# Will this change to a Trainium2 kernel pass its check?

The kernel runs 3 model parts in a row (beit, dsv2, gptneo) on the 8 cores of one Trainium2 chip. It is written with Tile and Bass and kept as a source tree under src/, which a build step joins into one file. The check builds it, runs it in the instruction-level simulator with the race detector on, and compares the outputs with a reference. The source before the change passes.

## The change

~~~diff
--- a/src/beit/attention.py
+++ b/src/beit/attention.py
@@ -26,6 +26,6 @@
     nc.tensor.wait_ge(s.dve, at[2])
     nc.tensor.wait_ge(s.act, at[1])
     at, left = attend(nc, arena, c, s, at, [512] * 8, scores, t.p, t.small[:, 8:40], (3, 7),
-                      lambda n: t.pt[:, n // 4, :, n % 4 * 128:n % 4 * 128 + 128], (0, 2, 4, 6), {0: (5, (2, 3)), 1: (8, (6, 7))}, mix, leave)
+                      lambda n: t.pt[:, n // 4, :, n % 4 * 128:n % 4 * 128 + 128], (0, 1, 2, 4, 5, 6), {0: (5, (2, 3)), 1: (8, (6, 7))}, mix, leave)
     return at
 
--- a/src/beit/loads.py
+++ b/src/beit/loads.py
@@ -11,5 +11,9 @@
     for name, w, key in (("wq", t.wq, "w_q"), ("wk", t.wk, "w_k"), ("wv", t.wv, "w_v"), ("wo", t.wo, "w_o"),
                          ("wup", t.wup, "w_up"), ("wdn", t.wdn, "w_down")):
         out["beit." + name] = (w[:], tiles(ins["beit_" + key][:, :]))
+    out |= {"beit.bob": (t.bob[:], ins["beit_b_o"][:].partition_broadcast(64)),
+            "beit.lsa": (t.lsa[:], ins["beit_ls_a"][:].partition_broadcast(64))}
     return out
+def own_rows(t, ins, pid):
+    return {"beit.xown": (t.xown[:], ins["beit_x"][bass.ds(pid * 64, 64), :])}
 
--- a/src/beit/norm_in.py
+++ b/src/beit/norm_in.py
@@ -1,8 +1,8 @@
 from concourse import mybir
-from src.common import consts
 from src.common.consts import first_column
 from src.common.order import NUMBER
 from src.common.sems import RING
+from src.common.warm import warm
 ALU = mybir.AluOpType
 ACT = mybir.ActivationFunctionType
 ON_ACT = (2, 3, 6, 7)
@@ -35,20 +35,16 @@
             turn = nc.tensor.transpose(out, t.h[:, i, k * 128:(k + 1) * 128], c.eye[:])
             if i == 3 and k % 2:
                 turn.then_inc(s.pe, 1)
-        if i == 2:
-            consts.turn_columns(nc, arena, c, s, "a", 7)
-    nc.vector.wait_ge(s.pe, 1)
-    consts.keep_columns(nc, arena, c, s, "a", 7)
-    nc.scalar.wait_ge(s.dve, 10)
-    nc.vector.wait_ge(s.dve, 10)
+        if i < 3:
+            warm(nc, arena, c, 6, 4)
     for k in range(8):
         src = arena.bank16(k // 2)[:, (k % 2) * 512:(k % 2 + 1) * 512]
         gain, bias = c.cols_a[:, g + k:g + k + 1], c.cols_a[:, b + k:b + k + 1]
         if k in ON_ACT:
-            nc.scalar.wait_ge(s.pe, 2 + k // 2)
+            nc.scalar.wait_ge(s.pe, 1 + k // 2)
             nc.scalar.activation(t.hT[:, k, :], src, ACT.Identity, bias=bias, scale=gain).then_inc(s.act, 1)
         else:
-            nc.vector.wait_ge(s.pe, 2 + k // 2)
+            nc.vector.wait_ge(s.pe, 1 + k // 2)
             nc.vector.tensor_scalar(t.hT[:, k, :], src, gain, bias, ALU.mult, ALU.add).then_inc(s.dve, 1)
-    return 5, 15, 14, 3
+    return 4, 15, 13, 3
 
--- a/src/beit/out_proj.py
+++ b/src/beit/out_proj.py
@@ -1,18 +1,13 @@
-import concourse.bass as bass
 from concourse import mybir
 from src.common.consts import first_column
 from src.common.order import NUMBER
 from src.common.sems import RING
 ALU = mybir.AluOpType
 ACT = mybir.ActivationFunctionType
-def load(nc, t, ins):
-    pid = nc.gpsimd.partition_id()
-    nc.gpsimd.dma_start(t.bob[:], ins["beit_b_o"][:].partition_broadcast(64))
-    nc.gpsimd.dma_start(t.lsa[:], ins["beit_ls_a"][:].partition_broadcast(64))
-    nc.gpsimd.dma_start(t.xown[:], ins["beit_x"][bass.ds(pid * 64, 64), :])
-    return pid
 def residual(nc, c, t, s):
     bd, ls = first_column("beit_b_down"), first_column("beit_ls_m")
+    for load in (NUMBER["beit.xown"], NUMBER["beit.bob"], NUMBER["beit.lsa"]):
+        nc.gpsimd.wait_ge(s.ring[load % RING], 16 * (load // RING + 1))
     nc.gpsimd.tensor_tensor(t.xres[:], t.bob[:], t.lsa[:], ALU.mult).then_inc(s.pool, 1)
     nc.gpsimd.wait_ge(s.pool, 1)
     nc.gpsimd.tensor_tensor(t.xres[:], t.xres[:], t.xown[:], ALU.add).then_inc(s.pool, 1)
--- a/src/beit/qkv.py
+++ b/src/beit/qkv.py
@@ -1,7 +1,7 @@
 from concourse import mybir
 from src.beit import config
 from src.beit.norm_in import ON_ACT
-from src.common.consts import first_column, keep_columns, turn_columns
+from src.common.consts import first_column
 from src.common.order import NUMBER
 from src.common.sems import RING
 ALU = mybir.AluOpType
@@ -35,8 +35,5 @@
     mm.then_inc(s.pe, 1)
     nc.scalar.wait_ge(s.pe, pe + 3)
     nc.scalar.copy(t.v[:, :, :], arena.bank(6).rearrange("p (r e) -> p r e", r=4)).then_inc(s.act, 1)
-    turn_columns(nc, arena, c, s, "b", 7)
-    nc.vector.wait_ge(s.pe, pe + 4)
-    keep_columns(nc, arena, c, s, "b", 7)
-    return pe + 4, act + 2, dve + 2, pool
+    return pe + 3, act + 2, dve + 1, pool
 
--- a/src/beit/stages.py
+++ b/src/beit/stages.py
@@ -1,31 +1,38 @@
 from src.beit import attention as mix
-from src.beit import finish, mlp, norm_in, out_proj, qkv
+from src.beit import finish, loads, mlp, norm_in, out_proj, qkv
 from src.common import consts
 from src.common.exchange import EVERY, gather, scatter
 from src.common.sems import settle
+from src.common.warm import warm
+from src.dsv2 import loads as dsv2_loads
 from src.dsv2 import weights
 def flat(x):
     return x[:].rearrange("p r k c -> p r (k c)")
 def start(k):
-    nc, c, t = k.nc, k.c, k.b
-    nc.scalar.preload_act_table_set("natural_log_exp_and_others")
-    consts.load_columns(nc, c, k.ins, "a", nc.scalar)
+    nc, c, s, t = k.nc, k.c, k.s, k.b
     done = {}
     with k.tc.tile_critical(name="loads_in", done=done):
         k.load(done, "beit.x0", "beit.hank1", [t.x, t.wq, t.wk, t.wv, t.hank])
-    consts.load_columns(nc, c, k.ins, "b", nc.sync)
+    consts.build(nc, c)
+    done = {}
+    with k.tc.tile_critical(name="columns", done=done):
+        nc.scalar.preload_act_table_set("natural_log_exp_and_others")
+        consts.load_columns(nc, c, s, k.ins)
+        at = consts.turn_columns(nc, k.arena, c, s)
+        done[(s.dve, at[2])] = [c.cols_a[:], c.cols_b[:]]
+        at = weights.diagonals(nc, c, k.d, s, at)
+        warm(nc, k.arena, c, 5, 12)
+        settle(done, s, at, [c.rows_a, c.rows_b, c.eye, c.ones, k.d.diag, *[k.arena.banks[i] for i in (5, 6, 7)]])
+    pid = nc.sync.partition_id()
+    k.loads |= loads.own_rows(t, k.ins, pid) | dsv2_loads.own_rows(k.d, k.ins, pid)
     done = {}
     with k.tc.tile_critical(name="loads_out", done=done):
-        k.load(done, "beit.wo", "dsv2.wkvr1", [t.wo, k.d.wqr, k.d.wkvr])
-    consts.build(nc, c)
+        k.load(done, "beit.xown", "dsv2.gates", [t.xown, t.bob, t.lsa, t.wo, k.d.wqr, k.d.wkvr, k.d.cs, k.d.kcs, k.d.gates])
 def residual(k):
-    nc, tc, c, s, t = k.nc, k.tc, k.c, k.s, k.b
-    pid = out_proj.load(nc, t, k.ins)
-    done = {}
-    with tc.tile_critical(name="beit_res", done=done):
-        at = out_proj.residual(nc, c, t, s)
+    c, s, t, done = k.c, k.s, k.b, {}
+    with k.tc.tile_critical(name="beit_res", done=done):
+        at = out_proj.residual(k.nc, c, t, s)
         settle(done, s, at, [t.xres, t.bob, t.lsa, t.xown, t.bls, c.cols_a])
-    return pid
 def attention(k):
     nc, tc, arena, c, s, t = k.nc, k.tc, k.arena, k.c, k.s, k.b
     done = {}
@@ -34,7 +41,7 @@
         at = qkv.run(nc, arena, c, t, s, at)
         at = mix.run(nc, arena, c, t, s, at)
         settle(done, s, at, [t.x, t.h, t.hT, t.stats, t.aggr, t.small, t.wq, t.wk, t.wv, t.qT, t.kT, t.v, t.p, t.pt, t.mixT, t.hank,
-                             c.eye, c.flip, c.rows_a, c.rows_b, c.cols_a, c.cols_b, c.eps6, *arena.banks])
+                             c.eye, c.flip, c.ones, c.cols_a, c.eps6, *arena.banks])
 def feed_forward(k):
     nc, tc, arena, c, s, t = k.nc, k.tc, k.arena, k.c, k.s, k.b
     land = [t.mixr, t.hall0, t.hall1, t.yall0, t.yall1, t.yall2, t.yall3]
@@ -43,7 +50,8 @@
         done = {}
         with tc.tile_critical(name="beit_out", done=done):
             nc.sync.wait_ge(s.pe, 1)
-            k.load(done, "dsv2.wkvr2", "beit.wup", [k.d.wkvr, t.wup])
+            k.load(done, "dsv2.wkvr2", "beit.wdn", [k.d.wkvr, t.wup, t.wdn])
+            warm(nc, arena, c, 4, 8)
             at = out_proj.project(nc, arena, t, s)
             at = weights.fold_query(nc, arena, c, k.d, s, at, range(4))
             at = out_proj.norm(nc, arena, c, t, s, at)
@@ -51,7 +59,7 @@
             done[(s.dve, at[2])] = [t.hs1[:]]
             at = out_proj.turn_residual(nc, arena, c, t, s, at)
             settle(done, s, at, [t.mixr, t.wo, t.lsa, t.xres, t.x1, t.stats, t.aggr, t.small, t.hn, t.x1bT, t.bls, k.d.diag, k.d.wqr, k.d.wqc,
-                                 c.eye, c.eye32, c.cols_a, c.eps6, *arena.banks])
+                                 c.eye, c.eye32, c.ones, c.cols_a, c.eps6, *arena.banks])
         for p in range(2):
             gather(cc, 1 + p, flat((t.hall0, t.hall1)[p]), (t.hs0, t.hs1)[p][:].rearrange("p k c -> p (k c)"))
         done = {}
@@ -64,7 +72,7 @@
         done = {}
         with tc.tile_critical(name="beit_mlp", done=done):
             nc.sync.wait_ge(s.pe, 1)
-            k.load(done, "beit.wdn", "dsv2.wo", [t.wdn, k.d.lift, k.d.wo])
+            k.load(done, "dsv2.lift", "dsv2.wg0", [k.d.lift, k.d.wo, k.d.wg])
             at = mlp.up(nc, arena, c, t, s)
             done[(s.pe, at[0])] = [t.wup[:], t.hall0[:], t.hall1[:]]
             at = mlp.down(nc, arena, t, s, at)
@@ -73,19 +81,20 @@
             settle(done, s, at, [t.wdn, t.hid, c.cols_a, *arena.banks])
         for p in range(4):
             scatter(cc, 3 + p, flat((t.yall0, t.yall1, t.yall2, t.yall3)[p]), flat((t.ysrc0, t.ysrc1, t.ysrc2, t.ysrc3)[p]))
-        nc.scalar.preload_act_table_set("natural_log_exp_and_others")
         done = {}
         with tc.tile_critical(name="beit_end", done=done):
+            nc.scalar.preload_act_table_set("natural_log_exp_and_others")
             at = finish.run(nc, arena, c, t, s)
             done[(s.dve, at[2] - 1)] = [t.h00[:]]
             settle(done, s, at, [t.yall0, t.yall1, t.yall2, t.yall3, t.y0T, t.x1bT, t.sq, t.rinv, t.h01, c.eye, c.ones, c.cols_a, c.eps6,
                                  *[arena.banks[i] for i in (1, 2, 4, 5, 6)]])
+def rows(k):
+    t, s, done = k.b, k.s, {}
+    with k.tc.tile_critical(name="beit_rows", done=done):
+        at = finish.natural(k.nc, k.arena, k.c, t, s)
+        settle(done, s, at, [t.y0T, t.y0, k.c.eye, k.arena.banks[3]])
 def output(k, cc, n):
-    nc, t, s = k.nc, k.b, k.s
-    done = {}
-    with k.tc.tile_critical(name="beit_rows", done=done):
-        at = finish.natural(nc, k.arena, k.c, t, s)
-        settle(done, s, at, [t.y0T, t.y0, k.c.eye, k.arena.banks[3]])
+    nc, t = k.nc, k.b
     gather(cc, n, k.rows0[:, :], t.y0[:], "R p c -> S (R p) c")
     nc.sync.dma_start(k.outs[0][:, :], k.rows0[:, :])
 
--- a/src/common/consts.py
+++ b/src/common/consts.py
@@ -40,17 +40,18 @@
     g.memset(c.eps5[:], 1e-5)
     g.memset(c.mask[:], 0.0)
     g.affine_select(c.mask[:], c.mask[:], [[-1, P]], ALU.is_ge, MASKED, base=0, channel_multiplier=1)
-def load_columns(nc, c, ins, group, engine):
-    rows, at = (c.rows_a if group == "a" else c.rows_b), 0
-    for key, n in COLUMNS[group]:
-        engine.dma_start(rows[at:at + n, :], ins[key][:].rearrange("(k p) -> k p", p=P))
-        at += n
-def turn_columns(nc, arena, c, s, group, bank):
-    n = sum(n for _, n in COLUMNS[group])
-    rows = c.rows_a if group == "a" else c.rows_b
-    nc.tensor.transpose(arena.bank16(bank)[:, 0:n], rows[0:n, :], c.eye[0:n, 0:n]).then_inc(s.pe, 1)
-def keep_columns(nc, arena, c, s, group, bank):
-    n = sum(n for _, n in COLUMNS[group])
-    cols = c.cols_a if group == "a" else c.cols_b
-    nc.vector.tensor_copy(cols[:, 0:n], arena.bank16(bank)[:, 0:n]).then_inc(s.dve, 1)
+def load_columns(nc, c, s, ins):
+    for group, rows, sem in (("a", c.rows_a, s.cols_a), ("b", c.rows_b, s.cols_b)):
+        at = 0
+        for key, n in COLUMNS[group]:
+            nc.scalar.dma_start(rows[at:at + n, :], ins[key][:].rearrange("(k p) -> k p", p=P)).then_inc(sem, 16)
+            at += n
+def turn_columns(nc, arena, c, s):
+    for i, (group, rows, cols, sem, bank) in enumerate((("a", c.rows_a, c.cols_a, s.cols_a, 7), ("b", c.rows_b, c.cols_b, s.cols_b, 6))):
+        n, out = sum(n for _, n in COLUMNS[group]), arena.bank16(bank)
+        nc.tensor.wait_ge(sem, 16 * len(COLUMNS[group]))
+        nc.tensor.transpose(out[:, 0:n], rows[0:n, :], c.eye[0:n, 0:n]).then_inc(s.pe, 1)
+        nc.vector.wait_ge(s.pe, i + 1)
+        nc.vector.tensor_copy(cols[:, 0:n], out[:, 0:n]).then_inc(s.dve, 1)
+    return 2, 0, 2, 0
 
--- a/src/common/order.py
+++ b/src/common/order.py
@@ -1,11 +1,12 @@
 ORDER = (
     "beit.x0", "beit.x1", "beit.x2", "beit.x3", "beit.wq", "beit.wk", "beit.wv", "beit.hank0", "beit.hank1",
-    "beit.wo", "dsv2.wqr", "dsv2.wkvr0", "dsv2.wkvr1",
-    "dsv2.wkvr2", "dsv2.wkvr3", "beit.wup",
-    "beit.wdn", "dsv2.lift", "dsv2.wo",
-    "gptneo.k0", "gptneo.k1", "dsv2.wg0", "dsv2.wu0",
+    "beit.xown", "beit.bob", "beit.lsa", "beit.wo", "dsv2.wqr", "dsv2.wkvr0", "dsv2.wkvr1",
+    "dsv2.cs0", "dsv2.cs1", "dsv2.cs2", "dsv2.cs3", "dsv2.kcs0", "dsv2.kcs1", "dsv2.kcs2", "dsv2.kcs3", "dsv2.gates",
+    "dsv2.wkvr2", "dsv2.wkvr3", "beit.wup", "beit.wdn",
+    "dsv2.lift", "dsv2.wo", "dsv2.wg0",
+    "gptneo.k0", "gptneo.k1", "dsv2.wu0",
     "dsv2.wg1", "dsv2.sg1", "dsv2.wu1", "dsv2.su1", "dsv2.wd0", "dsv2.wd1", "dsv2.wd2", "dsv2.wd3",
-    "gptneo.wq", "gptneo.wk", "gptneo.wv", "gptneo.v0", "gptneo.v1", "gptneo.wo",
+    "gptneo.wq", "gptneo.wk", "gptneo.wv", "gptneo.v0", "gptneo.v1", "gptneo.wo", "gptneo.bo",
 )
 NUMBER = {name: n for n, name in enumerate(ORDER)}
 
--- a/src/common/sems.py
+++ b/src/common/sems.py
@@ -2,6 +2,7 @@
 class Sems:
     def __init__(self, tc):
         self.pe, self.act, self.dve, self.pool, self.sp = (tc.alloc_semaphore(n) for n in ("pe", "act", "dve", "pool", "sp"))
+        self.cols_a, self.cols_b = tc.alloc_semaphore("cols_a"), tc.alloc_semaphore("cols_b")
         self.ring = [tc.alloc_semaphore(f"ring{i}") for i in range(RING)]
 def settle(done, s, at, tensors):
     for sem, value in zip((s.pe, s.act, s.dve, s.pool), at):
--- /dev/null
+++ b/src/common/warm.py
@@ -0,0 +1,4 @@
+def warm(nc, arena, c, bank, n):
+    for _ in range(n):
+        nc.tensor.matmul(arena.bank(bank), c.ones[:], c.eye[:].unsqueeze(1).broadcast_to([128, 4, 128]), start=True, stop=True)
+
--- a/src/dsv2/loads.py
+++ b/src/dsv2/loads.py
@@ -1,3 +1,4 @@
+import concourse.bass as bass
 from src.dsv2.config import SPLIT
 def tiles(ap):
     return ap.rearrange("(k p) n -> p k n", p=128)
@@ -18,5 +19,12 @@
     out["dsv2.wd1"] = (t.wd[0:64, 5, :], down[0, 640:704, :])
     out["dsv2.wd2"] = (t.wd[64:128, 5, :], shared[0:64, :])
     out["dsv2.wd3"] = (t.wd[0:112, 6, :], shared[64:176, :])
+    for q in range(4):
+        table = ins["dsv2_cos" if q < 2 else "dsv2_sin"]
+        out[f"dsv2.cs{q}"] = (t.cs[:, :, q * 32:(q + 1) * 32], table[:, :].rearrange("(i p) c -> p i c", p=128))
+    out["dsv2.gates"] = (t.gates[:, 0, :], ins["dsv2_gates"][:, 0].partition_broadcast(128))
     return out
+def own_rows(t, ins, pid):
+    own = bass.ds((pid * 64 + 256) % 384, 64)
+    return {f"dsv2.kcs{q}": (t.kcs[:, q * 32:(q + 1) * 32], ins["dsv2_cos" if q < 2 else "dsv2_sin"][own, :]) for q in range(4)}
 
--- a/src/dsv2/stages.py
+++ b/src/dsv2/stages.py
@@ -2,16 +2,12 @@
 from src.beit import stages as beit
 from src.common.exchange import EVERY, gather, scatter
 from src.common.sems import settle
+from src.common.warm import warm
 from src.dsv2 import attention as mix
 from src.dsv2 import config, down as out_sums, experts as hidden, finish as total, latents, lift, out_proj, query, weights
 from src.gptneo import stages as gptneo
 def start(k):
     nc, c, s, t = k.nc, k.c, k.s, k.d
-    weights.load_tables(nc, t, k.ins)
-    done = {}
-    with k.tc.tile_critical(name="dsv2_diag", done=done):
-        at = weights.diagonals(nc, c, t, s)
-        settle(done, s, at, [t.diag, c.eye, c.cols_b])
     done = {}
     with k.tc.tile_critical(name="dsv2_tables", done=done):
         at = weights.tables(nc, k.arena, c, t, s, config.SCALE)
@@ -19,50 +15,54 @@
 def attention(k):
     nc, tc, arena, c, s, t, b = k.nc, k.tc, k.arena, k.c, k.s, k.d, k.b
     land = [t.hT0, t.hT1, t.resid, t.lat, t.mix0, t.mix1]
-    with tc.collective(replica_groups=EVERY, shared_outs=[x[:] for x in land] + [k.rows0[:, :]], sems=7) as cc:
+    with tc.collective(replica_groups=EVERY, shared_outs=[x[:] for x in land], sems=6) as cc:
         for n, (dst, src) in enumerate(((t.hT0, b.h00), (t.hT1, b.h01))):
             gather(cc, n, beit.flat(dst), src[:].rearrange("p k c -> p (k c)"))
         scatter(cc, 2, beit.flat(t.resid), b.y0T[:].rearrange("p d (s k) c -> p (d s) (k c)", k=2))
         done = {}
         with tc.tile_critical(name="dsv2_entry", done=done):
             at = latents.project(nc, arena, c, t, s, (b.h00, b.h01))
+            warm(nc, arena, c, 6, 6)
             query.first_half(nc, arena, t)
             at = latents.turn(nc, arena, c, t, s, at)
             done[(s.dve, at[2])] = [t.lsrc[:]]
             at = query.second_half(nc, arena, t, s, at)
             settle(done, s, at, [b.h00, b.h01, t.wkvc, t.wqc, t.latn, t.ktmp, t.krot, t.kcs, t.small, t.hT0, t.hT1, t.qn, t.qr, t.qtab,
-                                 c.eye, c.cols_b, c.eps6, *[arena.banks[i] for i in (0, 1, 2, 3, 4, 5, 7)]])
+                                 c.eye, c.ones, c.cols_b, c.eps6, *arena.banks])
         gather(cc, 3, beit.flat(t.lat), t.lsrc[:].rearrange("p k c -> p (k c)"))
-        beit.output(k, cc, 6)
+        beit.rows(k)
         done = {}
         with tc.tile_critical(name="dsv2_mix", done=done):
             nc.sync.wait_ge(s.pe, 1)
-            k.load(done, "gptneo.k0", "dsv2.wu0", [k.g.kp, t.wg, t.wu])
+            k.load(done, "gptneo.k0", "dsv2.wu0", [k.g.kp, t.wu])
+            warm(nc, arena, c, 0, 10)
             at = lift.run(nc, arena, t, s)
             at, first = mix.run(nc, arena, c, t, s, at)
             done[(s.act, first)] = [t.mixs0[:]]
             settle(done, s, at, [t.lat, t.latv, t.lift, t.kn, t.v, t.qn, t.qr, t.p, t.pt, t.small, t.mixs1, t.resid, t.residg,
-                                 c.eye, c.mask, c.cols_b, *arena.banks])
+                                 c.eye, c.ones, c.mask, c.cols_b, *arena.banks])
         for h, (dst, src) in enumerate(((t.mix0, t.mixs0), (t.mix1, t.mixs1))):
             gather(cc, 4 + h, dst[:], src[:])
 def experts(k):
     nc, tc, arena, c, s, t = k.nc, k.tc, k.arena, k.c, k.s, k.d
-    with tc.collective(replica_groups=EVERY, shared_outs=[x[:] for x in (t.xg0, t.xg1, t.ssall, t.x2all)], sems=4) as cc:
+    with tc.collective(replica_groups=EVERY, shared_outs=[x[:] for x in (t.xg0, t.xg1, t.ssall, t.x2all)] + [k.rows0[:, :]], sems=5) as cc:
         done = {}
         with tc.tile_critical(name="dsv2_out", done=done):
+            warm(nc, arena, c, 3, 14)
             at = out_proj.run(nc, arena, c, t, s)
             done.update({(s.dve, 1): [t.xgs0[:]], (s.dve, 4): [t.xgs1[:]], (s.dve, 5): [t.x2T[:]]})
-            settle(done, s, at, [t.wo, t.mix0, t.mix1, t.resid, t.residg, t.x2T, t.sq, t.ssrow, c.ones, c.cols_b,
-                                 *[arena.banks[i] for i in (0, 1, 2)]])
+            settle(done, s, at, [t.wo, t.mix0, t.mix1, t.resid, t.residg, t.x2T, t.sq, t.ssrow, c.ones, c.eye, c.cols_b,
+                                 *[arena.banks[i] for i in (0, 1, 2, 3)]])
         gather(cc, 0, t.xg0[:], t.xgs0[:])
         gather(cc, 1, t.xg1[:], t.xgs1[:])
         gather(cc, 2, t.ssall[:], t.ssrow[:], "R p c -> S (R p) c")
         gather(cc, 3, t.x2all[:], t.x2T[:, :, 368:384], "R p m c -> S p R m c")
+        beit.output(k, cc, 4)
     gptneo.keys(k)
     done = {}
     with tc.tile_critical(name="dsv2_up", done=done):
         nc.sync.wait_ge(s.pe, 1)
-        k.load(done, "dsv2.wg1", "gptneo.wo", [t.wg, t.wu, t.wd, k.g.wq, k.g.wk, k.g.wv, k.g.vp, k.g.wo])
+        k.load(done, "dsv2.wg1", "gptneo.bo", [t.wg, t.wu, t.wd, k.g.wq, k.g.wk, k.g.wv, k.g.vp, k.g.wo, k.g.bo])
         at = hidden.up(nc, arena, c, t, s)
         settle(done, s, at, [t.xg0, t.xg1, t.wg, t.wu, t.ssall, t.rst, t.rstg, t.gates, t.t1, t.t2, t.sil, t.hid, c.ones32, c.eps6,
                              *[arena.banks[i] for i in range(5)]])
@@ -79,20 +79,22 @@
         at = out_sums.last_tokens(nc, arena, t, s)
         settle(done, s, at, [t.hid, t.wd, t.y16s, *[arena.banks[i] for i in (4, 5, 6, 7)]])
     gather(cc, 0, t.y16all[:], t.y16s[:], "R p c -> S (R p) c")
-def down(k, cc, m):
+def down(k, m, receivers):
     nc, arena, s, t = k.nc, k.arena, k.s, k.d
     done = {}
     with k.tc.tile_critical(name=f"dsv2_down{m}", done=done):
-        at = out_sums.piece(nc, arena, t, s, m, range(8))
+        at = out_sums.piece(nc, arena, t, s, m, receivers)
         settle(done, s, at, [t.hid, t.wd, (t.ysrc0, t.ysrc1)[m], *[arena.banks[i] for i in range(4)]])
+def spread(k, cc, m):
+    t = k.d
     scatter(cc, 1 + m, (t.yall0, t.yall1)[m][:], (t.ysrc0, t.ysrc1)[m][:])
-def finish(k, cc):
+def finish(k, m):
     nc, arena, s, t = k.nc, k.arena, k.s, k.d
-    for m in range(2):
-        done = {}
-        with k.tc.tile_critical(name=f"dsv2_end{m}", done=done):
-            at = total.run(nc, arena, k.c, t, s, m)
-            settle(done, s, at, [(t.yall0, t.yall1)[m], t.x2T, t.y1T, t.y1n, k.c.eye, arena.banks[4 + m], arena.banks[6 + m]])
-    gather(cc, 3, k.rows1[:, :].rearrange("(a p) c -> p a c", p=128), t.y1n[:], "R p a c -> S p a (R c)")
-    nc.sync.dma_start(k.outs[1][:, :], k.rows1[:, :])
+    done = {}
+    with k.tc.tile_critical(name=f"dsv2_end{m}", done=done):
+        at = total.run(nc, arena, k.c, t, s, m)
+        settle(done, s, at, [(t.yall0, t.yall1)[m], t.x2T, t.y1T, t.y1n, k.c.eye, arena.banks[4 + m], arena.banks[6 + m]])
+def output(k, cc):
+    gather(cc, 3, k.rows1[:, :].rearrange("(a p) c -> p a c", p=128), k.d.y1n[:], "R p a c -> S p a (R c)")
+    k.nc.sync.dma_start(k.outs[1][:, :], k.rows1[:, :])
 
--- a/src/dsv2/weights.py
+++ b/src/dsv2/weights.py
@@ -1,24 +1,17 @@
-import concourse.bass as bass
 from concourse import mybir
 from src.common.consts import first_column
 from src.common.order import NUMBER
 from src.common.sems import RING
 ALU = mybir.AluOpType
 ACT = mybir.ActivationFunctionType
-def load_tables(nc, t, ins):
-    pid = nc.sync.partition_id()
-    own = bass.ds((pid * 64 + 256) % 384, 64)
-    for q in range(4):
-        src = ins["dsv2_cos" if q < 2 else "dsv2_sin"]
-        nc.sync.dma_start(t.cs[:, :, q * 32:(q + 1) * 32], src[:, :].rearrange("(i p) c -> p i c", p=128))
-        nc.sync.dma_start(t.kcs[:, q * 32:(q + 1) * 32], src[own, :])
-    nc.sync.dma_start(t.gates[:, 0, :], ins["dsv2_gates"][:, 0].partition_broadcast(128))
-def diagonals(nc, c, t, s):
+def diagonals(nc, c, t, s, at):
+    pe, act, dve, pool = at
     g = first_column("dsv2_g_a")
+    nc.vector.wait_ge(s.dve, dve)
     for k in range(16):
-        d = nc.gpsimd.tensor_scalar(t.diag[:, k, :], c.eye[:], c.cols_b[:, g + k:g + k + 1], None, ALU.mult)
-    d.then_inc(s.pool, 1)
-    return 0, 0, 0, 1
+        d = nc.vector.tensor_scalar(t.diag[:, k, :], c.eye[:], c.cols_b[:, g + k:g + k + 1], None, ALU.mult)
+    d.then_inc(s.dve, 1)
+    return pe, act, dve + 1, pool
 def fold_query(nc, arena, c, t, s, at, tiles):
     pe, act, dve, pool = at
     load = NUMBER["dsv2.wqr"]
@@ -57,6 +50,9 @@
     nc.gpsimd.tensor_copy(w[:, :, :, 224:256], w[:, :, :, 128:160]).then_inc(s.pool, 1)
     return pe, act, dve, pool + 1
 def tables(nc, arena, c, t, s, scale):
+    for name in ("cs0", "cs1", "cs2", "cs3", "kcs0", "kcs1", "kcs2", "kcs3", "gates"):
+        load = NUMBER["dsv2." + name]
+        nc.gpsimd.wait_ge(s.ring[load % RING], 16 * (load // RING + 1))
     nc.gpsimd.tensor_scalar(t.cs[:, :, 64:96], t.cs[:, :, 64:96], -1.0, None, ALU.mult).then_inc(s.pool, 1)
     nc.gpsimd.tensor_scalar(t.kcs[:, 64:96], t.kcs[:, 64:96], -1.0, None, ALU.mult)
     nc.gpsimd.tensor_copy(t.gates[0:64, 1, :], t.gates[0:64, 0, :]).then_inc(s.pool, 1)
--- a/src/gptneo/loads.py
+++ b/src/gptneo/loads.py
@@ -7,5 +7,6 @@
             out[f"gptneo.{name}{h}"] = (w[:, h, :, :], ins[key][:, h, :, :].rearrange("b s e -> s b e"))
     for name, w in (("wq", t.wq), ("wk", t.wk), ("wv", t.wv), ("wo", t.wo)):
         out["gptneo." + name] = (w[:], tiles(ins["gptneo_w_" + name[1]][:, :]))
+    out["gptneo.bo"] = (t.bo[:], ins["gptneo_b_o"][:].partition_broadcast(16))
     return out
 
--- a/src/gptneo/stages.py
+++ b/src/gptneo/stages.py
@@ -14,28 +14,33 @@
     with k.tc.tile_critical(name="gptneo_keys", done=done):
         at = weights.turn_keys(nc, arena, c, t, s)
         settle(done, s, at, [t.kp, c.eye, arena.banks[5], arena.banks[6]])
-def projections(k, pid):
+def normed(k):
     nc, tc, arena, c, s, t = k.nc, k.tc, k.arena, k.c, k.s, k.g
-    nc.gpsimd.dma_start(t.bo[:], k.ins["gptneo_b_o"][:].partition_broadcast(16))
     done = {}
     with tc.tile_critical(name="gptneo_norm", done=done):
+        nc.scalar.preload_act_table_set("natural_log_exp_and_others")
         at = norm.gathered(nc, arena, t, k.d, s)
         at = norm.run(nc, arena, c, t, s, at)
         settle(done, s, at, [k.d.y16all, k.d.x2all, t.sel, t.xT, t.sums, t.cen, t.sq, t.hT, c.ones32, c.cols_b, c.eps5,
                              *[arena.banks[i] for i in (4, 5, 6)]])
     done = {}
     with tc.tile_critical(name="gptneo_own", done=done):
-        at = out_proj.own_residual(nc, t, s, pid)
+        at = out_proj.own_residual(nc, t, s, k.pid)
         settle(done, s, at, [t.xT, t.xr])
+def projections(k):
+    nc, tc, arena, s, t = k.nc, k.tc, k.arena, k.s, k.g
+    done = {}
+    with tc.tile_critical(name="gptneo_qkv", done=done):
+        at = qkv.run(nc, arena, t, s)
+        settle(done, s, at, [t.wq, t.wk, t.wv, t.hT, t.qf, t.qb, t.prod, t.vn, *[arena.banks[i] for i in (4, 5, 6)]])
 def attention(k, cc):
     nc, tc, arena, c, s, t = k.nc, k.tc, k.arena, k.c, k.s, k.g
     done = {}
     with tc.tile_critical(name="gptneo_mix", done=done):
-        at = qkv.run(nc, arena, t, s)
-        at = mix.scores(nc, arena, c, t, s, at)
+        at = mix.scores(nc, arena, c, t, s, (0, 0, 0, 0))
         at = mix.softmax(nc, arena, c, t, s, at)
         at = mix.mix(nc, arena, c, t, s, at)
-        settle(done, s, at, [t.wq, t.wk, t.wv, t.hT, t.qf, t.qb, t.prod, t.vn, t.kp, t.vp, t.sT, t.small, t.p, t.diag, t.pT, t.mix,
+        settle(done, s, at, [t.qb, t.prod, t.vn, t.kp, t.vp, t.sT, t.small, t.p, t.diag, t.pT, t.mix,
                              c.eye, c.eye32, c.ones32, *[arena.banks[i] for i in (4, 5, 6, 7)]])
     gather(cc, 4, t.mixall[:], t.mix[:])
 def output(k, cc):
--- a/src/schedule.py
+++ b/src/schedule.py
@@ -16,6 +16,7 @@
         self.arena = Arena(tc.nc)
         self.c = Names(self.arena, consts.TABLE)
         self.s = Sems(tc)
+        self.pid = tc.nc.gpsimd.partition_id()
         self.b = Names(self.arena, beit_plan.TABLE)
         self.d = Names(self.arena, dsv2_plan.TABLE)
         self.g = Names(self.arena, gptneo_plan.TABLE)
@@ -29,7 +30,7 @@
     k = Kernel(tc, ins, outs)
     beit.start(k)
     beit.attention(k)
-    pid = beit.residual(k)
+    beit.residual(k)
     dsv2.start(k)
     gptneo.start(k)
     beit.feed_forward(k)
@@ -37,10 +38,16 @@
     dsv2.experts(k)
     with dsv2.sums(k) as cc:
         dsv2.last_tokens(k, cc)
-        dsv2.down(k, cc, 0)
-        gptneo.projections(k, pid)
-        dsv2.down(k, cc, 1)
+        dsv2.down(k, 0, range(8))
+        dsv2.spread(k, cc, 0)
+        gptneo.normed(k)
+        dsv2.down(k, 1, range(4))
+        gptneo.projections(k)
+        dsv2.finish(k, 0)
+        dsv2.down(k, 1, range(4, 8))
+        dsv2.spread(k, cc, 1)
         gptneo.attention(k, cc)
-        dsv2.finish(k, cc)
+        dsv2.finish(k, 1)
+        dsv2.output(k, cc)
         gptneo.output(k, cc)
 
~~~

## Review

The diff replaces direct queue loads by k.load, which takes names from k.loads, and stores k.pid in Kernel.__init__ of src/schedule.py. Its first hunk ends before the body of load. How does load issue the transfers of ORDER, and which semaphores do they count on?

~~~text
$ cat -n src/schedule.py | sed -n '1,60p'
1	from src.beit import stages as beit
2	from src.common import consts, stream
3	from src.common.arena import BF16, Arena, Names
4	from src.common.sems import Sems
5	from src.dsv2 import stages as dsv2
6	from src.dsv2 import loads as dsv2_loads
7	from src.dsv2 import plan as dsv2_plan
8	from src.beit import loads as beit_loads
9	from src.beit import plan as beit_plan
10	from src.gptneo import loads as gptneo_loads
11	from src.gptneo import plan as gptneo_plan
12	from src.gptneo import stages as gptneo
13	class Kernel:
14	    def __init__(self, tc, ins, outs):
15	        self.tc, self.nc, self.ins, self.outs = tc, tc.nc, ins, outs
16	        self.arena = Arena(tc.nc)
17	        self.c = Names(self.arena, consts.TABLE)
18	        self.s = Sems(tc)
19	        self.b = Names(self.arena, beit_plan.TABLE)
20	        self.d = Names(self.arena, dsv2_plan.TABLE)
21	        self.g = Names(self.arena, gptneo_plan.TABLE)
22	        self.rows0 = tc.nc.dram_tensor("y0_rows", [512, 1024], BF16)
23	        self.rows1 = tc.nc.dram_tensor("y1_rows", [384, 2048], BF16)
24	        self.loads = beit_loads.loads(self.b, ins) | dsv2_loads.loads(self.d, ins) | gptneo_loads.loads(self.g, ins)
25	    def load(self, done, first, last, tensors):
26	        stream.issue(self.nc, self.s, self.loads, first, last)
27	        done[(self.s.sp, 1)] = [x[:] for x in tensors]
28	def run(tc, ins, outs):
29	    k = Kernel(tc, ins, outs)
30	    beit.start(k)
31	    beit.attention(k)
32	    pid = beit.residual(k)
33	    dsv2.start(k)
34	    gptneo.start(k)
35	    beit.feed_forward(k)
36	    dsv2.attention(k)
37	    dsv2.experts(k)
38	    with dsv2.sums(k) as cc:
39	        dsv2.last_tokens(k, cc)
40	        dsv2.down(k, cc, 0)
41	        gptneo.projections(k, pid)
42	        dsv2.down(k, cc, 1)
43	        gptneo.attention(k, cc)
44	        dsv2.finish(k, cc)
45	        gptneo.output(k, cc)
~~~

Lines 25 to 27 answer: load calls stream.issue, which line 2 imports from src.common, and offers semaphore sp at 1 as the completion of all its tensors. How does stream.issue number transfers, wait for free ring entries and increment, and does it demand that names between first and last are contiguous in ORDER?

~~~text
$ cat -n src/common/stream.py | sed -n '1,40p'
1	from src.common.order import NUMBER, ORDER
2	from src.common.sems import RING
3	def issue(nc, s, loads, first, last):
4	    for n in range(NUMBER[first], NUMBER[last] + 1):
5	        dst, src = loads[ORDER[n]]
6	        if n >= RING:
7	            nc.sync.wait_ge(s.ring[n % RING], 16 * (n // RING))
8	        nc.sync.dma_start(dst, src).then_inc(s.ring[n % RING], 16)
9	    nc.sync.nop().then_inc(s.sp, 1)
~~~

Lines 4 to 9 of stream.py answer: transfers run contiguously in ORDER, each after its predecessor in the same ring entry, and sp rises after the issue rather than after completion, so sp at 1 alone does not show that a transfer has completed. The diff moves gptneo.bo onto this path; where is bo read, and which ring waits and RING value stand in src/?

~~~text
$ grep -rnE 's\.ring|RING =|t\.bo\b|load = NUMBER|NUMBER\["gptneo|g\.bo\b|NUMBER\[f' src
src/gptneo/stages.py:19:    nc.gpsimd.dma_start(t.bo[:], k.ins["gptneo_b_o"][:].partition_broadcast(16))
src/gptneo/stages.py:46:        settle(done, s, at, [t.mixall, t.wo, t.xr, t.bo, t.o, k.c.eye, arena.banks[5]])
src/gptneo/attention.py:46:    for load in (NUMBER["gptneo.v0"], NUMBER["gptneo.v1"]):
src/gptneo/attention.py:47:        nc.tensor.wait_ge(s.ring[load % RING], 16 * (load // RING + 1))
src/gptneo/weights.py:10:            load = NUMBER[f"gptneo.k{h}"]
src/gptneo/weights.py:11:            nc.tensor.wait_ge(s.ring[load % RING], 16 * (load // RING + 1))
src/gptneo/out_proj.py:11:    load = NUMBER["gptneo.wo"]
src/gptneo/out_proj.py:12:    nc.tensor.wait_ge(s.ring[load % RING], 16 * (load // RING + 1))
src/gptneo/out_proj.py:19:    nc.vector.tensor_tensor(t.o[:], out, t.bo[:], ALU.add).then_inc(s.dve, 1)
src/gptneo/qkv.py:9:        load = NUMBER["gptneo." + name]
src/gptneo/qkv.py:10:        nc.tensor.wait_ge(s.ring[load % RING], 16 * (load // RING + 1))
src/common/stream.py:4:    for n in range(NUMBER[first], NUMBER[last] + 1):
src/common/stream.py:7:            nc.sync.wait_ge(s.ring[n % RING], 16 * (n // RING))
src/common/stream.py:8:        nc.sync.dma_start(dst, src).then_inc(s.ring[n % RING], 16)
src/common/sems.py:1:RING = 24
src/beit/norm_in.py:13:        load = NUMBER[f"beit.x{i}"]
src/beit/norm_in.py:14:        nc.vector.wait_ge(s.ring[load % RING], 16 * (load // RING + 1))
src/beit/mlp.py:9:    load = NUMBER["beit.wup"]
src/beit/mlp.py:10:    nc.tensor.wait_ge(s.ring[load % RING], 16 * (load // RING + 1))
src/beit/mlp.py:24:    load = NUMBER["beit.wdn"]
src/beit/mlp.py:25:    nc.tensor.wait_ge(s.ring[load % RING], 16 * (load // RING + 1))
src/beit/attention.py:10:        nc.tensor.wait_ge(s.ring[n % RING], 16 * (n // RING + 1))
src/beit/out_proj.py:22:    load = NUMBER["beit.wo"]
src/beit/out_proj.py:23:    nc.tensor.wait_ge(s.ring[load % RING], 16 * (load // RING + 1))
src/beit/qkv.py:18:        nc.tensor.wait_ge(s.ring[n % RING], 16 * (n // RING + 1))
src/beit/qkv.py:31:    load = NUMBER["beit.wv"]
src/beit/qkv.py:32:    nc.tensor.wait_ge(s.ring[load % RING], 16 * (load // RING + 1))
src/dsv2/down.py:7:            load = NUMBER["dsv2." + part]
src/dsv2/down.py:8:            nc.tensor.wait_ge(s.ring[load % RING], 16 * (load // RING + 1))
src/dsv2/experts.py:10:        load = NUMBER["dsv2." + part]
src/dsv2/experts.py:11:        nc.tensor.wait_ge(s.ring[load % RING], 16 * (load // RING + 1))
src/dsv2/lift.py:6:    load = NUMBER["dsv2.lift"]
src/dsv2/lift.py:7:    nc.tensor.wait_ge(s.ring[load % RING], 16 * (load // RING + 1))
src/dsv2/weights.py:24:    load = NUMBER["dsv2.wqr"]
src/dsv2/weights.py:25:    nc.tensor.wait_ge(s.ring[load % RING], 16 * (load // RING + 1))
src/dsv2/weights.py:40:            load = NUMBER[f"dsv2.wkvr{part}"]
src/dsv2/weights.py:41:            nc.tensor.wait_ge(s.ring[load % RING], 16 * (load // RING + 1))
src/dsv2/out_proj.py:9:    load = NUMBER["dsv2.wo"]
src/dsv2/out_proj.py:10:    nc.tensor.wait_ge(s.ring[load % RING], 16 * (load // RING + 1))
~~~

The grep answers: bo is read at out_proj.py line 19 of src/gptneo, RING is 24, and no ring wait over the listed lines names gptneo.bo; lines 11 and 12 name gptneo.wo. Which engine and semaphores order that read, what precedes it, and could a neighbouring wait cover the transfer?

~~~text
$ cat -n src/gptneo/out_proj.py | sed -n '1,30p'
1	import concourse.bass as bass
2	from concourse import mybir
3	from src.common.order import NUMBER
4	from src.common.sems import RING
5	ALU = mybir.AluOpType
6	def own_residual(nc, t, s, pid):
7	    nc.gpsimd.tensor_copy(t.xr[:], t.xT[:, bass.ds(pid * 2, 2), :]).then_inc(s.pool, 1)
8	    return 0, 0, 0, 1
9	def run(nc, arena, c, t, s):
10	    out = arena.bank(5, 256, rows=16)
11	    load = NUMBER["gptneo.wo"]
12	    nc.tensor.wait_ge(s.ring[load % RING], 16 * (load // RING + 1))
13	    for k in range(16):
14	        mm = nc.tensor.matmul(out, t.mixall[:, k // 2, (k % 2) * 16:(k % 2) * 16 + 16], t.wo[:, k, :], start=k == 0, stop=k == 15)
15	        for m in range(2 if k == 0 else 0):
16	            nc.tensor.matmul(out[:, m * 128:(m + 1) * 128], t.xr[:, m, :], c.eye[:], start=False, stop=False)
17	    mm.then_inc(s.pe, 1)
18	    nc.vector.wait_ge(s.pe, 1)
19	    nc.vector.tensor_tensor(t.o[:], out, t.bo[:], ALU.add).then_inc(s.dve, 1)
20	    return 1, 0, 1, 0
~~~

The diff adds own_rows with bass.ds to src/beit/loads.py without showing an import of bass there, which would stop the build if it is absent. Which files of src/ import bass?

~~~text
$ grep -rnE 'concourse\.bass|import bass|clear|alloc_semaphore|preload_act|partition_id' src
src/gptneo/out_proj.py:1:import concourse.bass as bass
src/common/sems.py:4:        self.pe, self.act, self.dve, self.pool, self.sp = (tc.alloc_semaphore(n) for n in ("pe", "act", "dve", "pool", "sp"))
src/common/sems.py:5:        self.ring = [tc.alloc_semaphore(f"ring{i}") for i in range(RING)]
src/beit/stages.py:11:    nc.scalar.preload_act_table_set("natural_log_exp_and_others")
src/beit/stages.py:76:        nc.scalar.preload_act_table_set("natural_log_exp_and_others")
src/beit/out_proj.py:1:import concourse.bass as bass
src/beit/out_proj.py:9:    pid = nc.gpsimd.partition_id()
src/beit/loads.py:1:import concourse.bass as bass
src/dsv2/weights.py:1:import concourse.bass as bass
src/dsv2/weights.py:9:    pid = nc.sync.partition_id()
~~~

Lines 18 and 19 answer: vector reads bo after pe 1, and the tensor engine waited at line 12 for gptneo.wo alone. The other grep showed beit/loads.py imports bass at line 1. stream.py line 8 issues wo, then bo on the sync queue: do docs let two transfers of one queue complete in order?

~~~text
$ grep -rnE '[Qq]ueue.*(order|FIFO|complet|finish)|(order|FIFO|complet|finish).*[Qq]ueue|race detector|happens.before' docs
(library or docs, not printed)
~~~

The grep answers: 05-dma-engines.md lines 425 to 427 and 520 say that a DMA which reads what an earlier DMA wrote is not ordered behind it by a shared queue and has to be issued after a wait for the first one's completion semaphore. The load of bo sits in tile_critical with sp in done; what do docs say Tile waits for when a critical section ends or a reader follows, transfers included?

~~~text
$ grep -rnE 'tile_critical|done=' docs
(library or docs, not printed)
~~~

The grep points to 02-tile.md lines 118 to 160 for done and to line 86, which treats a transfer that signals only a kernel semaphore as a user Tile does not see. What do the rules from line 115 on make a later reader of bo wait for, when bo is listed under sp at 1?

~~~text
$ cat -n docs/trainium-docs/programming-models/02-tile.md | sed -n '116,166p'
(library or docs, not printed)
~~~

Lines 147 and 151 to 153 answer: with done=, later code that depends on the section's use of a listed tile waits for the listed value, here sp at 1. Separately, the diff moves cs, kcs, gates, diag and wg0 earlier. Which bytes does the plan that schedule.py line 7 imports give them, and with which neighbours?

~~~text
$ cat -n src/dsv2/plan.py | sed -n '1,80p'
1	from src.common.arena import BF16, F32
2	TABLE = {
3	    "dsv2.wqr": ("raw", 0, [128, 16, 384], BF16),
4	    "dsv2.wkvr": ("raw", 12288, [128, 16, 576], BF16),
5	    "dsv2.wqc": ("attn", 0, [128, 8, 512], BF16),
6	    "dsv2.wkvc": ("attn", 8192, [128, 8, 576], BF16),
7	    "dsv2.lift": ("attn", 17408, [128, 4, 512], BF16),
8	    "dsv2.wo": ("attn", 21504, [128, 16, 256], BF16),
9	    "dsv2.wg": ("gate", 0, [128, 16, 880], BF16),
10	    "dsv2.wu": ("up", 0, [128, 16, 880], BF16),
11	    "dsv2.wd": ("down", 0, [128, 7, 2048], BF16),
12	    "dsv2.diag": ("act", 2048, [128, 16, 128], BF16),
13	    "dsv2.qtab": ("const", 3200, [128, 384], F32),
14	    "dsv2.cs": ("const", 4736, [128, 3, 128], BF16),
15	    "dsv2.kcs": ("const", 5504, [64, 128], BF16),
16	    "dsv2.gates": ("const", 5760, [128, 2, 384], BF16),
17	    "dsv2.lsrc": ("const", 7296, [128, 5, 64], BF16),
18	    "dsv2.latn": ("const", 7936, [64, 512], BF16),
19	    "dsv2.krot": ("const", 8960, [64, 2, 64], BF16),
20	    "dsv2.ktmp": ("const", 9216, [64, 2, 64], F32),
21	    "dsv2.small": ("const", 9728, [128, 64], F32),
22	    "dsv2.hT0": ("early", 0, [128, 8, 4, 64], BF16),
23	    "dsv2.hT1": ("early", 4096, [128, 8, 4, 64], BF16),
24	    "dsv2.lat": ("early", 8192, [128, 8, 5, 64], BF16),
25	    "dsv2.mix0": ("early", 13312, [128, 8, 384], BF16),
26	    "dsv2.mix1": ("early", 19456, [128, 8, 384], BF16),
27	    "dsv2.resid": ("early", 25600, [128, 8, 2, 64], BF16),
28	    "dsv2.qn": ("early", 27648, [128, 2, 384], BF16),
29	    "dsv2.qr": ("early", 29184, [128, 2, 384], BF16),
30	    "dsv2.kn": ("early", 30720, [128, 2, 384], BF16),
31	    "dsv2.v": ("early", 32256, [128, 3, 256], BF16),
32	    "dsv2.pt": ("early", 33792, [128, 2, 3, 384], BF16),
33	    "dsv2.p": ("early", 38400, [128, 3, 384], BF16),
34	    "dsv2.latv": ("act", 2048, [128, 4, 384], BF16),
35	    "dsv2.mixs0": ("act", 5120, [128, 384], BF16),
36	    "dsv2.mixs1": ("act", 5888, [128, 384], BF16),
37	    "dsv2.x2T": ("raw", 24576, [128, 2, 384], F32),
38	    "dsv2.residg": ("act", 6656, [128, 2, 384], BF16),
39	    "dsv2.xgs0": ("act", 8192, [128, 384], BF16),
40	    "dsv2.xgs1": ("act", 8960, [128, 384], BF16),
41	    "dsv2.sq": ("act", 9728, [128, 2, 384], BF16),
42	    "dsv2.ssrow": ("act", 11264, [1, 384], F32),
43	    "dsv2.xg0": ("early", 0, [128, 8, 384], BF16),
44	    "dsv2.xg1": ("early", 6144, [128, 8, 384], BF16),
45	    "dsv2.x2all": ("early", 12288, [128, 8, 2, 16], F32),
46	    "dsv2.ssall": ("early", 40960, [8, 384], F32),
47	    "dsv2.rst": ("early", 27648, [128, 384], F32),
48	    "dsv2.rstg": ("early", 29184, [128, 2, 384], F32),
49	    "dsv2.t1": ("early", 32256, [128, 2, 384], F32),
50	    "dsv2.t2": ("early", 35328, [128, 2, 384], F32),
51	    "dsv2.sil": ("early", 38400, [128, 2, 384], BF16),
52	    "dsv2.hid": ("act", 0, [128, 7, 384], BF16),
53	    "dsv2.ysrc0": ("early", 13312, [128, 8, 384], BF16),
54	    "dsv2.ysrc1": ("early", 19456, [128, 8, 384], BF16),
55	    "dsv2.yall0": ("gate", 0, [128, 8, 384], BF16),
56	    "dsv2.yall1": ("gate", 6144, [128, 8, 384], BF16),
57	    "dsv2.y16all": ("gate", 12288, [128, 2048], BF16),
58	    "dsv2.y16s": ("gate", 20992, [16, 2048], BF16),
59	    "dsv2.y1T": ("gate", 25088, [128, 2, 384], BF16),
60	    "dsv2.y1n": ("gate", 26624, [128, 3, 256], BF16),
61	}
~~~

Lines 12, 14 to 16 place diag at act 2048 with 4096 bytes, and cs, kcs and gates at const 4736, 5504 and 5760. The diff writes diag before the first BEiT attention and reads it after. Which BEiT tiles, xown, bob, lsa and wdn included, lie in act, const and the regions of the early loads?

~~~text
$ cat -n src/beit/plan.py | sed -n '1,70p'
1	from src.common.arena import BF16, F32
2	TABLE = {
3	    "beit.wq": ("early", 0, [128, 8, 128], BF16),
4	    "beit.wk": ("early", 2048, [128, 8, 128], BF16),
5	    "beit.wv": ("early", 4096, [128, 8, 128], BF16),
6	    "beit.wo": ("early", 6144, [128, 8, 1024], BF16),
7	    "beit.wup": ("early", 22528, [128, 8, 512], BF16),
8	    "beit.wdn": ("early", 30720, [128, 4, 1024], BF16),
9	    "beit.hank": ("early", 38912, [128, 2, 896], BF16),
10	    "beit.x": ("down", 0, [128, 4, 1024], BF16),
11	    "beit.h": ("down", 8192, [128, 4, 1024], BF16),
12	    "beit.hT": ("down", 16384, [128, 8, 512], BF16),
13	    "beit.qT": ("down", 24576, [128, 512], BF16),
14	    "beit.kT": ("down", 25600, [128, 512], BF16),
15	    "beit.v": ("down", 26624, [128, 4, 128], BF16),
16	    "beit.mixT": ("down", 27648, [128, 512], BF16),
17	    "beit.pt": ("down", 8192, [128, 2, 4, 512], BF16),
18	    "beit.p": ("gate", 0, [128, 3, 512], BF16),
19	    "beit.x1": ("down", 16384, [64, 1024], F32),
20	    "beit.hn": ("down", 20480, [64, 1024], BF16),
21	    "beit.bob": ("up", 0, [64, 1024], BF16),
22	    "beit.xown": ("up", 2048, [64, 1024], BF16),
23	    "beit.lsa": ("up", 4096, [64, 1024], BF16),
24	    "beit.xres": ("up", 6144, [64, 1024], F32),
25	    "beit.hs0": ("act", 8192, [128, 4, 64], BF16),
26	    "beit.hs1": ("act", 8704, [128, 4, 64], BF16),
27	    "beit.x1bT": ("act", 9216, [128, 8, 64], F32),
28	    "beit.hall0": ("up", 10240, [128, 8, 4, 64], BF16),
29	    "beit.hall1": ("up", 14336, [128, 8, 4, 64], BF16),
30	    "beit.yall0": ("up", 18432, [128, 8, 2, 64], BF16),
31	    "beit.yall1": ("up", 20480, [128, 8, 2, 64], BF16),
32	    "beit.yall2": ("up", 22528, [128, 8, 2, 64], BF16),
33	    "beit.yall3": ("up", 24576, [128, 8, 2, 64], BF16),
34	    "beit.mixr": ("up", 26624, [128, 8, 64], BF16),
35	    "beit.ysrc0": ("down", 8192, [128, 8, 2, 64], BF16),
36	    "beit.ysrc1": ("down", 10240, [128, 8, 2, 64], BF16),
37	    "beit.ysrc2": ("down", 12288, [128, 8, 2, 64], BF16),
38	    "beit.ysrc3": ("down", 14336, [128, 8, 2, 64], BF16),
39	    "beit.hid": ("down", 24576, [128, 4, 512], BF16),
40	    "beit.y0T": ("act", 11264, [128, 2, 8, 64], BF16),
41	    "beit.h00": ("act", 8192, [128, 4, 64], BF16),
42	    "beit.h01": ("act", 8704, [128, 4, 64], BF16),
43	    "beit.y0": ("act", 0, [64, 1024], BF16),
44	    "beit.sq": ("act", 6656, [128, 512], BF16),
45	    "beit.rinv": ("act", 13312, [128, 64], F32),
46	    "beit.stats": ("act", 13568, [128, 4, 2, 6], F32),
47	    "beit.aggr": ("act", 13760, [128, 4, 2], F32),
48	    "beit.small": ("act", 13824, [128, 64], F32),
49	    "beit.bls": ("act", 14080, [128, 8], F32),
50	}
~~~

Lines 3 to 49 answer: act 2048 to 6144 meets y0, sq or any other listed BEiT tile nowhere, and wdn at early 30720 ends at hank's 38912. The diff also issues bo in dsv2_up rather than after last_tokens. Which region and offset does bo have, and does an earlier tile of dsv2 lie on it?

~~~text
$ grep -rnE '"gptneo\.' src/gptneo/plan.py
3:    "gptneo.wq": ("raw", 0, [128, 16, 256], BF16),
4:    "gptneo.wk": ("raw", 8192, [128, 16, 256], BF16),
5:    "gptneo.wv": ("raw", 16384, [128, 16, 256], BF16),
6:    "gptneo.kp": ("attn", 0, [128, 2, 16, 128], BF16),
7:    "gptneo.vp": ("attn", 8192, [128, 2, 16, 128], BF16),
8:    "gptneo.wo": ("attn", 16384, [128, 16, 256], BF16),
9:    "gptneo.bo": ("attn", 24576, [16, 256], BF16),
10:    "gptneo.sel": ("const", 9984, [128, 16], BF16),
11:    "gptneo.oall": ("gate", 16384, [16, 8, 256], BF16),
12:    "gptneo.mixall": ("gate", 20480, [128, 8, 32], BF16),
13:    "gptneo.xT": ("up", 0, [128, 16, 16], BF16),
14:    "gptneo.cen": ("up", 512, [128, 16, 16], F32),
15:    "gptneo.sq": ("up", 1536, [128, 16, 16], F32),
16:    "gptneo.hT": ("up", 2560, [128, 16, 16], BF16),
17:    "gptneo.sums": ("up", 3072, [128, 4, 16], F32),
18:    "gptneo.qf": ("up", 3328, [128, 32], F32),
19:    "gptneo.qb": ("up", 3456, [128, 32], BF16),
20:    "gptneo.vn": ("up", 3520, [128, 32], F32),
21:    "gptneo.prod": ("up", 3648, [128, 32], F32),
22:    "gptneo.sT": ("up", 3776, [128, 32], F32),
23:    "gptneo.pT": ("up", 3904, [128, 32], BF16),
24:    "gptneo.mix": ("up", 3968, [128, 32], BF16),
25:    "gptneo.small": ("up", 4032, [32, 16], F32),
26:    "gptneo.diag": ("up", 4096, [32, 32], F32),
27:    "gptneo.p": ("up", 4224, [32, 128], BF16),
28:    "gptneo.o": ("up", 4480, [16, 256], BF16),
29:    "gptneo.xr": ("up", 4992, [128, 2, 16], BF16),
~~~

Line 9 answers: bo is at attn 24576 with 512 bytes per partition, inside dsv2.wo (21504 plus 8192), which dsv2_out has finished with in program order. In another hunk, attend in src/beit/attention.py receives the tuple (0, 1, 2, 4, 5, 6) rather than (0, 2, 4, 6). What is that argument?

~~~text
$ grep -rnE 'attend|def (scores|mix|leave)|sbanks|score_banks|banks\[|% len\(|spots|wait_ge\(s\.(pe|act|dve), (at|pe|act|dve)\b.*(len|done|seen|\[)' src
src/gptneo/stages.py:16:        settle(done, s, at, [t.kp, c.eye, arena.banks[5], arena.banks[6]])
src/gptneo/stages.py:25:                             *[arena.banks[i] for i in (4, 5, 6)]])
src/gptneo/stages.py:39:                             c.eye, c.eye32, c.ones32, *[arena.banks[i] for i in (4, 5, 6, 7)]])
src/gptneo/stages.py:46:        settle(done, s, at, [t.mixall, t.wo, t.xr, t.bo, t.o, k.c.eye, arena.banks[5]])
src/gptneo/attention.py:7:def scores(nc, arena, c, t, s, at):
src/gptneo/attention.py:43:def mix(nc, arena, c, t, s, at):
src/common/arena.py:30:        return self.banks[i][0:rows, 0:cols]
src/common/arena.py:32:        return self.banks[i][:, :].bitcast(BF16)
src/common/softmax.py:5:def attend(nc, arena, c, s, at, widths, scores, p, m, turned, dst, on_act, after, mix, leave):
src/beit/stages.py:63:            settle(done, s, at, [k.d.diag, k.d.wqr, k.d.wkvr, k.d.wqc, k.d.wkvc, *[arena.banks[i] for i in (1, 2, 4, 5, 6)]])
src/beit/stages.py:82:                                 *[arena.banks[i] for i in (1, 2, 4, 5, 6)]])
src/beit/stages.py:88:        settle(done, s, at, [t.y0T, t.y0, k.c.eye, k.arena.banks[3]])
src/beit/attention.py:5:from src.common.softmax import attend
src/beit/attention.py:11:    def scores(n):
src/beit/attention.py:17:    def mix(h):
src/beit/attention.py:20:            mm = nc.tensor.matmul(arena.banks[4 + h][own, :], t.v[:, r, own], t.pt[:, h, r, :], start=r == 0, stop=r == 3)
src/beit/attention.py:22:    def leave(h):
src/beit/attention.py:24:        nc.scalar.activation(t.mixT[own, :], arena.banks[4 + h][own, :], ACT.Identity,
src/beit/attention.py:26:    nc.tensor.wait_ge(s.dve, at[2])
src/beit/attention.py:27:    nc.tensor.wait_ge(s.act, at[1])
src/beit/attention.py:28:    at, left = attend(nc, arena, c, s, at, [512] * 8, scores, t.p, t.small[:, 8:40], (3, 7),
src/dsv2/stages.py:18:        settle(done, s, at, [t.cs, t.kcs, t.gates, t.qtab, c.eye, k.arena.banks[7]])
src/dsv2/stages.py:34:                                 c.eye, c.cols_b, c.eps6, *[arena.banks[i] for i in (0, 1, 2, 3, 4, 5, 7)]])
src/dsv2/stages.py:56:                                 *[arena.banks[i] for i in (0, 1, 2)]])
src/dsv2/stages.py:68:                             *[arena.banks[i] for i in range(5)]])
src/dsv2/stages.py:80:        settle(done, s, at, [t.hid, t.wd, t.y16s, *[arena.banks[i] for i in (4, 5, 6, 7)]])
src/dsv2/stages.py:87:        settle(done, s, at, [t.hid, t.wd, (t.ysrc0, t.ysrc1)[m], *[arena.banks[i] for i in range(4)]])
src/dsv2/stages.py:95:            settle(done, s, at, [(t.yall0, t.yall1)[m], t.x2T, t.y1T, t.y1n, k.c.eye, arena.banks[4 + m], arena.banks[6 + m]])
src/dsv2/attention.py:3:from src.common.softmax import attend
src/dsv2/attention.py:11:    def scores(n):
src/dsv2/attention.py:17:    def mix(h):
src/dsv2/attention.py:23:    def leave(h):
src/dsv2/attention.py:26:    nc.tensor.wait_ge(s.act, at[1])
src/dsv2/attention.py:27:    nc.tensor.wait_ge(s.dve, at[2])
src/dsv2/attention.py:28:    (pe, act, dve, pool), left = attend(
~~~

The last result names the argument changed in beit/attention.py on_act (softmax.py line 5), so the tuple is copy indices rather than banks; its bank use was not shown. The weightiest hazard is the gptneo.bo read without a ring wait. Does the check report a data race?

## Verdict

1. The change moves small loads onto the sync ring, builds columns and diag earlier, adds warm matmuls and splits the final stages.
2. Old gptneo.bo: a plain gpsimd dma_start (gptneo/stages.py:19), whose completion Tile tracked for the read at gptneo/out_proj.py:19.
3. New bo: stream.py:8 issues it with an increment of its ring semaphore; sp rises at line 9, after issue. The done rule in 02-tile.md makes later code that depends on the section's use of bo wait for the value bo is listed under, sp at 1.
4. out_proj.py:11-12 waits for gptneo.wo, then vector waits for pe 1 and reads bo. bo comes after wo in ORDER and counts on another ring entry. The ring grep shows no wait naming gptneo.bo; the diff adds none. With RING 24, bo is number 49, ring 1, whose earlier numbers are 1 (beit.x1) and 25 (dsv2.wkvr2), so no wait for either covers bo. The race detector likely fires on this read.
5. The diff gives xown, bob, lsa, cs, kcs and gates ring waits in residual and tables.
6. Placement: diag (act 2048 to 6144) meets no attention tile in beit/plan.py; wdn ends where hank begins; bo lies on dsv2.wo, which dsv2_out settles earlier.
7. on_act: the pairs (2, 3) and (6, 7) likely remain the last ACT and DVE copies. The body of attend, the warm banks and the final split were not checked and stay open, weighed below bo.

Forecast: data race.

## The check

~~~text
tile_stack_beit_dsv2_gptneo.py: 43 modules, 1574 lines
E   concourse.bass_interp.WorkerRaceCondition: Worker process crashed during simulation: 1 (exit code 1), 4 (exit code 1), 5 (exit code 1), 7 (exit code 1)
E   Worker 1 raised bass_rust.RaceCondition: Single-core race (core 0)
E   READ(timed_kernel/gptneo.bo_219) without proper synchronization with prior op WRITE(timed_kernel/gptneo.bo_219) that updates ring1 to 48, but this READ only waited on ring1 >= 32. The prior op is SDMA packets on HWDGE queue of SP (qSPDynamicHW) engines 0,1,2,3,4,5,6,7,8,9,10,11,12,13,14,15 (#49 on engine 0).
E   Prior Instruction I-1680 :  SP DMACopy wait:S[ring1]>=32 out=[dt.bfloat16@timed_kernel/gptneo.bo_219_set:[[256, 16], [1, 256]]] in=[dt.bfloat16@gptneo_b_o_set:[[0, 16], [1, 256]]] queue=qSPDynamicHW mode=Copy oob_is_err=True cce_op=AluOpType.bypass single_packet=False ant_dge_precooked=True  update:S[ring1]+=16 layer=timed_kernel
E   Current Instruction I-2553 : DVE TensorTensor wait:S[DMAHOSTGEN0_88]>=112 out=[dt.bfloat16@timed_kernel/gptneo.o_238_set:[[256, 16], [1, 256]]] in=[dt.float32@bank5_set:[[512, 16], [1, 256]], dt.bfloat16@timed_kernel/gptneo.bo_219_set:[[256, 16], [1, 256]]] op=AluOpType.add  update:S[dve]++1 layer=timed_kernel
E   Prior WRITE AP: PhysicalAccessPattern(ap=[[256, 16], [1, 256]], offset=0, dtype=dt.bfloat16, dynamic_ap_info=None, memref='timed_kernel/gptneo.bo_219', memsetref='timed_kernel/gptneo.bo_219_set', shape_register=None, bass_ap=None)
E   Current READ AP: PhysicalAccessPattern(ap=[[256, 16], [1, 256]], offset=0, dtype=dt.bfloat16, dynamic_ap_info=None, memref='timed_kernel/gptneo.bo_219', memsetref='timed_kernel/gptneo.bo_219_set', shape_register=None, bass_ap=None)
E   Shadow view of prior WRITE:1394
E   Shadow view of current READ:1394
E   Prior Instruction Traceback:
E     File "test_sim_stack_beit_dsv2_gptneo.py", line 1161, in test_tile_stack_beit_dsv2_gptneo
E       _rtest()
E     File "test_sim_stack_beit_dsv2_gptneo.py", line 867, in test_tile_stack_beit_dsv2_gptneo
E       _ret = tile_stack_beit_dsv2_gptneo_kernel(tc, ins, outs)
E     File "src/main.py:6, in tile_stack_beit_dsv2_gptneo_kernel
E       schedule__run(tc, ins, outs)
E     File "src/schedule.py:38, in schedule__run
E       dsv2_stages__experts(k)
E     File "src/dsv2/stages.py:65, in dsv2_stages__experts
E       k.load(done, "dsv2.wg1", "gptneo.bo", [t.wg, t.wu, t.wd, k.g.wq, k.g.wk, k.g.wv, k.g.vp, k.g.wo, k.g.bo])
E     File "src/schedule.py:27, in load
E       common_stream__issue(self.nc, self.s, self.loads, first, last)
E     File "src/common/stream.py:8, in common_stream__issue
E       nc.sync.dma_start(dst, src).then_inc(s.ring[n % common_sems__RING], 16)
E   Current Instruction Traceback:
E     File "test_sim_stack_beit_dsv2_gptneo.py", line 1161, in test_tile_stack_beit_dsv2_gptneo
E       _rtest()
E     File "test_sim_stack_beit_dsv2_gptneo.py", line 867, in test_tile_stack_beit_dsv2_gptneo
E       _ret = tile_stack_beit_dsv2_gptneo_kernel(tc, ins, outs)
E     File "src/main.py:6, in tile_stack_beit_dsv2_gptneo_kernel
E       schedule__run(tc, ins, outs)
E     File "src/schedule.py:52, in schedule__run
E       gptneo_stages__output(k, cc)
E     File "src/gptneo/stages.py:50, in gptneo_stages__output
E       at = gptneo_out_proj__run(nc, arena, k.c, t, s)
E     File "src/gptneo/out_proj.py:19, in gptneo_out_proj__run
E       nc.vector.tensor_tensor(t.o[:], out, t.bo[:], gptneo_out_proj__ALU.add).then_inc(s.dve, 1)
E   caused by RuntimeError: in instruction I-2553: OpDebugInfo(OpDebugInfoData { op_name: None, tensorizer_id: None, filename: Some("tile_stack_beit_dsv2_gptneo.py"), lineno: Some(1130), bass_funcname: Some("gptneo_out_proj__run"), kernel_name: Some("test_tile_stack_beit_dsv2_gptneo:timed_kernel"), 
E   (The other workers' errors are in this exception's `raised`, and on stderr.)
1 failed
~~~

## Finding the cause

The verdict run reports the race on gptneo.bo: the write brings ring1 to 48, while the read had waited for 32 at most. Workers 4, 5 and 7 crashed as well, and their messages were not in the printed part. Do the lines of check.log for those workers name bo too, or another tile?

~~~text
$ grep -rnE 'without proper synchronization|RaceCondition|Conflict|uninitialized|potentially' check.log
33:bass_rust.RaceCondition: Single-core race (core 3)
95:bass_rust.RaceCondition: Single-core race (core 0)
157:bass_rust.RaceCondition: Single-core race (core 6)
219:bass_rust.RaceCondition: Single-core race (core 4)
277:E   concourse.bass_interp.WorkerRaceCondition: Worker process crashed during simulation: 1 (exit code 1), 4 (exit code 1), 5 (exit code 1), 7 (exit code 1)
278:E   Worker 1 raised bass_rust.RaceCondition: Single-core race (core 0)
279:E   READ(timed_kernel/gptneo.bo_219) without proper synchronization with prior op WRITE(timed_kernel/gptneo.bo_219) that updates ring1 to 48, but this READ only waited on ring1 >= 32. The prior op is SDMA packets on HWDGE queue of SP (qSPDynamicHW) engines 0,1,2,3,4,5,6,7,8,9,10,11,12,13,14,15 (#49 on engine 0).
~~~

The RaceCondition lines of check.log name cores 0, 3, 4 and 6 but no tile; line 279, the message of worker 1, is the one printed line that names a pair, on gptneo.bo. The patch gives the vector engine the ring wait that gptneo/out_proj.py lacked. Does the check pass with the read ordered after the transfer?

The detector names READ gptneo.bo by DVE at src/gptneo/out_proj.py line 19 against the SP transfer that brings ring1 to 48, while the reader had waited for 32. The change removed the gpsimd dma_start of bo from gptneo/stages.py, which Tile tracked, added gptneo.bo at the end of ORDER and widened the dsv2_up load to it. stream.py line 8 increments only the ring semaphore on completion, and line 9 raises sp after the issue, so the done entry shows no completion. bo is number 49, so 49 % 24 = 1 and 16 * (49 // 24 + 1) = 48. out_proj.py line 12 waits for gptneo.wo, number 48 on ring 0, and the change added no wait for bo.

~~~diff
--- a/src/gptneo/out_proj.py
+++ b/src/gptneo/out_proj.py
@@ -15,6 +15,8 @@
         for m in range(2 if k == 0 else 0):
             nc.tensor.matmul(out[:, m * 128:(m + 1) * 128], t.xr[:, m, :], c.eye[:], start=False, stop=False)
     mm.then_inc(s.pe, 1)
+    load = NUMBER["gptneo.bo"]
+    nc.vector.wait_ge(s.ring[load % RING], 16 * (load // RING + 1))
     nc.vector.wait_ge(s.pe, 1)
     nc.vector.tensor_tensor(t.o[:], out, t.bo[:], ALU.add).then_inc(s.dve, 1)
     return 1, 0, 1, 0
~~~

The race on gptneo.bo should go away, since DVE waits for ring1 at 48 before line 19 reads it. The transfer is issued in dsv2_up well before, so no cycle should arise. The check likely passes; wrong output values from the final split or the warm matmuls, which were not read in full, would appear only now.

~~~text
tile_stack_beit_dsv2_gptneo.py: 43 modules, 1576 lines
Relative error of output 0 in the simulator: 3.505e-03
Relative error of output 1 in the simulator: 6.065e-03
Relative error of output 2 in the simulator: 6.448e-03
1 passed
~~~

## Why

The change moves the load of gptneo.bo from a gpsimd dma_start in src/gptneo/stages.py to stream.issue, where the transfer increments its ring semaphore and a separate nop raises sp after the issue; load lists bo under sp at 1. As number 49 with RING 24, bo brings ring1 to 48. In src/gptneo/out_proj.py the tensor engine waited for gptneo.wo on ring0, and DVE read bo at line 19 with no wait for ring1 at 48. The check raised RaceCondition on that pair: the read had waited for ring1 at 32. The second run adds this DVE wait and nothing else, and passes, which isolates the missing wait.

In these runs, bo loaded through stream.issue raced when DVE read it without a wait for its ring count, and held once DVE waited for that count before the read.

Read before the verdict: src/schedule.py:1-60, src/common/stream.py:1-40, src/gptneo/out_proj.py:1-30, docs/trainium-docs/programming-models/02-tile.md:116-166, src/dsv2/plan.py:1-80, src/beit/plan.py:1-70.
